# Will this change to a Trainium2 kernel pass its check?

The kernel runs 3 model parts in a row (vith, stable3, phimoe) on the 8 cores of one Trainium2 chip. It is written with Tile and Bass and kept as a source tree under src/, which a build step joins into one file. The check builds it, runs it in the instruction-level simulator with the race detector on, and compares the outputs with a reference. The source before the change passes.

## The change

~~~diff
--- a/src/phimoe/load.py
+++ b/src/phimoe/load.py
@@ -6,11 +6,11 @@
     return [Load(w, *((w[:, :, n * c.FF:(n + 1) * c.FF], rows_of(env.ins["phimoe_" + name][e, :, :])) for n, name in enumerate(("w_gate", "w_up"))))]
 def down(env):
     env.w_down3, loads = {}, []
-    rows = [env.ins["phimoe_w_down"][e, :, :].rearrange("(j m) d -> m j d", m=c.FT) for e in range(c.EXPERTS)]
+    rows = [env.ins["phimoe_w_down"][e, :, :].rearrange("(j m) d -> j m d", m=c.FT) for e in range(c.EXPERTS)]
     for n in range(4):
         for e in range(c.EXPERTS):
             w = env.w_down3[e, n] = env.place("phimoe.w_down", 4 * e + n)
-            loads.append(Load(w, *((w[64 * (m % 2):64 * (m % 2) + 64, m // 2, :], rows[e][m, :, n * 512:(n + 1) * 512]) for m in range(c.FT))))
+            loads.append(Load(w, *((w[64 * odd:64 * odd + 64, 0:4 - odd, :], rows[e][:, odd::2, n * 512:(n + 1) * 512]) for odd in range(2))))
     return loads
 def gates(env):
     g = env.gates = env.place("phimoe.gates")
--- a/src/schedule.py
+++ b/src/schedule.py
@@ -19,7 +19,7 @@
     env.arena = Arena(sbuf, psum, bufs, SBUF_BYTES)
     print("arena peak", env.arena.peak)
     env.stream, env.rank0, env.moves = Stream(env), Rank0(env), {}
-    env.x1, env.x1_parts, env.h2T_all, env.hidT, env.got, env.y0, env.got_mix, env.got3, env.w_in = {}, {}, {}, {}, {}, {}, {}, {}, {}
+    env.x1, env.x1_parts, env.h2T_all, env.hidT, env.got, env.y0, env.got_mix, env.got3, env.w_in, env.mixT = ({} for _ in range(10))
     with tc.manual_schedule(engines={PE, ACT, DVE, POOL}):
         begin(env)
         vith(env)
@@ -50,14 +50,13 @@
         ln2.clear(env, g)
     bias = fold.Bias(env, (attend.MIX, 0, 1)).steps()
     attn.run(env, bias[0:5])
-    for g in c.GROUPS:
-        oproj.begin(env, g)
+    oproj.begin(env, c.Z)
     for n in range(3):
         oproj.piece(env, c.Z, n)
+    oproj.begin(env, c.R)
     h2 = ln2.normalize(env, c.Z)
     oproj.piece(env, c.R, 0)
     ln2.turned(env, c.Z, h2)
-    down.open_exchanges(env, c.Z)
     ln2.keep(env, c.Z)
     oproj.piece(env, c.R, 1)
     oproj.piece(env, c.R, 2)
@@ -65,13 +64,15 @@
     for step in bias[5:]:
         step()
     warm.pe(env, 10, 2)
-    up.run(env, c.Z, [lambda: ln2.turned(env, c.R, h2), lambda: ln2.keep(env, c.R)], fold.weight_steps(env),
+    weights = fold.weight_steps(env)
+    up.run(env, c.Z, [lambda: ln2.turned(env, c.R, h2), lambda: ln2.keep(env, c.R)], weights[0:6],
            lambda last: env.stream.start(moe_load.up(env, 0), after=last))
+    down.open_exchanges(env, c.Z)
     lm_hand.open_exchanges(env)
     down.open_exchanges(env, c.R)
     layer.begin(env)
     sums = reduce.Reduce(env, c.Z, (0, 1, 2))
-    down.run(env, c.Z, [lambda m=m: sums.begin(m) for m in range(3)])
+    down.run(env, c.Z, [lambda m=m: sums.begin(m) for m in range(3)], weights[6:])
     up.run(env, c.R)
     moe.prepare(env)
     for m in range(3):
--- a/src/stable3/fold.py
+++ b/src/stable3/fold.py
@@ -3,7 +3,6 @@
 from src.common.env import F32
 from src.stable3 import config as c
 OP = mybir.AluOpType
-ACT = mybir.ActivationFunctionType
 STRIP = 32
 def columns(env):
     b = env.b_cols = env.place("stable3.b_cols")
@@ -30,6 +29,6 @@
     return [lambda k=k: _weight(env, k) for k in range(c.KT)]
 def _weight(env, k):
     lo, hi, gain = env.w_lo[:, :, k, :], env.w_hi[:, :, k, :], env.consts.column
-    env.nc.scalar.activation(lo, lo, ACT.Copy, scale=gain("stable3_g_a", k))
+    env.nc.vector.tensor_scalar_mul(lo, lo, gain("stable3_g_a", k))
     env.nc.vector.scalar_tensor_tensor(lo, hi, gain("stable3_g_a", c.KT + k), lo, op0=OP.mult, op1=OP.add)
 
--- a/src/vith/attn.py
+++ b/src/vith/attn.py
@@ -1,5 +1,5 @@
 from concourse import mybir
-from src.common import attend, mm, turn
+from src.common import attend, mm
 from src.common.env import BF16
 from src.common.exchange import Exchange
 from src.vith import config as c
@@ -37,29 +37,18 @@
         attend.weights(env, env.pT[self.g][:, first:first + n, j, :], ps[:], c.SCALE)
 class Mix:
     def __init__(self, env, g):
-        self.env, self.g, self.rows = env, g, {}
-        self.sendA, self.sendB = env.place(g.buf("mixA")), env.place(g.buf("mixB"))
+        self.env, self.g, self.rows = env, g, env.place(g.buf("mix"))
     def values(self, n):
         env, pT = self.env, self.env.pT[self.g]
-        ps = env.bank((attend.MIX, attend.SCORES[0])[n % 2], [128, c.HEADS, c.HD + 1], name="mix")
+        ps = env.bank((attend.MIX, *attend.SCORES[0:1], attend.SCORES[1])[n % 3], [128, c.HEADS, c.HD + 1], name="mix")
         for h in range(c.HEADS):
             mm.group(env, ps[:, h, :], [(pT[:, h, j, n * 128:(n + 1) * 128], env.v[:, j, h, :]) for j in range(c.TILES)])
-        rows = self.rows[n] = env.place("vith.mix", n % 3)
-        attend.divide(env, rows[:].rearrange("p (h e) -> p h e", h=c.HEADS), ps[:], c.HEADS, c.HD)
-    def turn(self, n):
-        env, rows = self.env, self.rows[n]
-        pA, pB = (env.bank(attend.SCORES[1] + x, [128, 128], BF16, "mixT") for x in range(2))
-        turn.block(env, pA[:], rows[:, 0:128])
-        turn.block(env, pB[0:32, :], rows[:, 128:160])
-        own = slice(16 * n, 16 * n + 16)
-        mm.copy(env, "act", self.sendA[:, :, own], pA[:].rearrange("p (s b) -> p s b", b=16))
-        mm.copy(env, "dve", self.sendB[:, :, own], pB[0:32, :].rearrange("p (s b) -> p s b", b=16))
+        attend.divide(env, self.rows[:, n, :].rearrange("p (h e) -> p h e", h=c.HEADS), ps[:], c.HEADS, c.HD)
     def send(self):
-        self.env.moves[self.g, "mix"].send(("rearrange", self.sendA, "R p S j -> S p R j", {}),
-                                           ("rearrange", self.sendB, "R (x b) S j -> S (R b) x j", {"b": 16}))
+        self.env.moves[self.g, "mix"].scatter(self.rows, "R (S b) i f -> S (i b) R f", b=16)
 def open_exchange(env, g):
-    env.got_mix[g] = env.place(g.buf("gotA")), env.place(g.buf("gotB"))
-    env.moves[g, "mix"] = Exchange(env, *env.got_mix[g])
+    env.got_mix[g] = env.place(g.buf("got_mix"))
+    env.moves[g, "mix"] = Exchange(env, env.got_mix[g])
 def run(env, fillers):
     env.pT = {}
     z0, z1, r = Unit(env, c.Z, (0,)), Unit(env, c.Z, (1,)), Unit(env, c.R, (0, 1))
@@ -76,19 +65,16 @@
     z.values(0)
     r.rows()
     z.values(1)
-    for n in range(4):
+    back[0]()
+    z.values(2)
+    back[1]()
+    z.values(3)
+    z.send()
+    for n in range(2, 6):
         back[n]()
-        z.turn(n)
-        if n < 2:
-            z.values(n + 2)
-    z.send()
-    back[4]()
-    back[5]()
     mm.load_table(env, ACT.Gelu_apprx_tanh)
     m = Mix(env, c.R)
     m.values(0)
     m.values(1)
-    m.turn(0)
-    m.turn(1)
     m.send()
 
--- a/src/vith/down.py
+++ b/src/vith/down.py
@@ -6,13 +6,16 @@
     env.got[g] = [env.place(g.buf("got"), m) for m in range(3)]
     for m, (_, width) in enumerate(c.cuts()):
         env.moves[g, "down", m] = Exchange(env, env.got[g][m][:, :, 0:width])
-def run(env, g, between=()):
+def run(env, g, between=(), fillers=()):
+    fillers = list(fillers)
     for m, (at, width) in enumerate(c.cuts()):
         part = env.place(g.buf("part"), m)
         for n in range(g.tiles):
             ps = env.bank(BANKS[(g.tiles * m + n) % 3], [128, width], name="down")
             mm.group(env, ps[:], [(env.hidT[g][:, f, n * 128:(n + 1) * 128], env.w_down[:, f, at:at + width]) for f in range(c.FT)])
             mm.copy(env, "act" if n % 2 else "dve", part[:, n, 0:width], ps[:])
+            if fillers:
+                fillers.pop(0)()
         env.moves[g, "down", m].scatter(part[:, :, 0:width], "R (S b) i d -> S (R b) i d", b=16)
         if m < len(between):
             between[m]()
--- a/src/vith/load.py
+++ b/src/vith/load.py
@@ -10,13 +10,11 @@
     loads.insert(3, Load(b, *((b[:, n * 160:(n + 1) * 160], env.ins["vith_b_" + x][:].unsqueeze(0)) for n, x in enumerate("qkv"))))
     return loads
 def rest(env):
-    w_o = env.ins["vith_w_o"][:, :].rearrange("(r f) d -> r f d", r=8)
-    A, B = env.w_oA, env.w_oB = env.place("vith.w_oA"), env.place("vith.w_oB")
+    w_o = env.w_o = env.place("vith.w_o")
     env.b_o, env.b_down = env.place("vith.b_o"), env.place("vith.b_down")
     env.w_up, env.w_down = env.place("vith.w_up"), env.place("vith.w_down")
     return [
-        Load(A, (A[:], w_o[:, 0:128, :].rearrange("r p d -> p r d"))),
-        Load(B, *((B[16 * r:16 * r + 16, :, :], w_o[r, 128:160, :].rearrange("(x b) d -> b x d", b=16)) for r in range(8))),
+        Load(w_o, (w_o[:], rows_of(env.ins["vith_w_o"]))),
         Load(env.b_o, (env.b_o[:], env.ins["vith_b_o"][:].unsqueeze(0))),
         Load(env.b_down, (env.b_down[:], env.ins["vith_b_down"][:].partition_broadcast(64))),
         Load(env.w_up, (env.w_up[:], rows_of(env.ins["vith_w_up"]))),
--- a/src/vith/oproj.py
+++ b/src/vith/oproj.py
@@ -1,13 +1,21 @@
+from src.common import mm, turn
+from src.common.env import BF16
 from src.vith import config as c
 def begin(env, g):
+    mixT, got = env.place(g.buf("mixT")), env.got_mix[g][:].rearrange("t r f -> t (r f)")
+    for half in range(2):
+        n = c.KT // 2
+        ps = env.bank(6 + half, [128, n, g.own], BF16, "mixT")
+        for k in range(n):
+            turn.block(env, ps[:, k, :], turn.features(got, c.KT, half * n + k))
+        mm.copy(env, "act" if half else "dve", mixT[:, half * n:half * n + n, :], ps[:])
+    env.mixT[g] = mixT
     env.x1[g] = [env.bank((0 if g is c.Z else 3) + n, [g.own, width], name="x1") for n, (_, width) in enumerate(c.cuts())]
 def piece(env, g, n):
-    nc, (gotA, gotB), (at, width) = env.nc, env.got_mix[g], c.cuts()[n]
+    nc, (at, width) = env.nc, c.cuts()[n]
     out, cols = env.x1[g][n][:], slice(at, at + width)
     nc.tensor.matmul(out, env.consts.ones[0:1, 0:g.own], env.b_o[:, cols], start=True, stop=False)
     nc.tensor.matmul(out, env.consts.ident[0:g.own, 0:g.own], env.x_own[g][:, cols], start=False, stop=False)
-    for r in range(8):
-        nc.tensor.matmul(out, gotA[:, r, :], env.w_oA[:, r, cols], start=False, stop=False)
-    for x in range(2):
-        nc.tensor.matmul(out, gotB[:, x, :], env.w_oB[:, x, cols], start=False, stop=x == 1)
+    for k in range(c.KT):
+        nc.tensor.matmul(out, env.mixT[g][:, k, :], env.w_o[:, k, cols], start=False, stop=k == c.KT - 1)
 
--- a/src/vith/plan.py
+++ b/src/vith/plan.py
@@ -10,9 +10,7 @@
     Buf("vith.qk", (P, 320), BF16, "vith.qkv", "vith.qkv", 3),
     Buf("vith.v", (P, c.TILES, c.HEADS, c.HD + 1), BF16, "vith.qkv", "vith.attn.r"),
     Buf("vith.qkT", (P, 4, c.TOKENS), BF16, "start", "vith.attn.r"),
-    Buf("vith.mix", (P, 160), BF16, "vith.attn.z", "vith.attn.r", 3),
-    Buf("vith.w_oA", (P, 8, c.DIM), BF16, "start", "vith.oproj.r"),
-    Buf("vith.w_oB", (P, 2, c.DIM), BF16, "start", "vith.oproj.r"),
+    Buf("vith.w_o", (P, c.KT, c.DIM), BF16, "start", "vith.oproj.r"),
     Buf("vith.b_o", (1, c.DIM), BF16, "start", "vith.oproj.r"),
     Buf("vith.b_down", (64, c.DIM), BF16, "start", "vith.up.z"),
     Buf("vith.w_up", (P, c.KT, c.FF), BF16, "start", "vith.up.r"),
@@ -25,10 +23,9 @@
     turned = at("ln2") if g is c.Z else "vith.up.z"
     return (
         Buf(g.buf("pT"), (P, c.HEADS, c.TILES, g.tokens), BF16, "vith.attn.z", at("attn")),
-        Buf(g.buf("mixA"), (P, 8, g.own), BF16, at("attn"), at("oproj")),
-        Buf(g.buf("mixB"), (32, 8, g.own), BF16, at("attn"), at("oproj")),
-        Buf(g.buf("gotA"), (P, 8, g.own), BF16, "start", at("oproj")),
-        Buf(g.buf("gotB"), (P, 2, g.own), BF16, "start", at("oproj")),
+        Buf(g.buf("mix"), (P, g.tiles, 160), BF16, at("attn"), at("oproj")),
+        Buf(g.buf("got_mix"), (g.own, 8, 160), BF16, "start", at("oproj")),
+        Buf(g.buf("mixT"), (P, c.KT, g.own), BF16, "vith.oproj.z", at("oproj")),
         Buf(g.buf("x_own"), (g.own, c.DIM), BF16, "start", at("oproj")),
         Buf(g.buf("x1_hi"), (P, c.DIM), BF16, "vith.attn.z", at("reduce")),
         Buf(g.buf("x1_lo"), (P, c.DIM), BF16, "vith.attn.z", at("reduce")),
~~~

## Review

Nothing has been printed yet beyond the change itself. This read of src/schedule.py opens the main order of the kernel: where do the moved calls of oproj.begin, down.open_exchanges and the fold steps stand relative to the other stages?

~~~text
$ cat -n src/schedule.py | sed -n '1,80p'
1	import concourse.bass as bass
2	from concourse import mybir
3	from src.common import attend, consts, warm
4	from src.common.arena import Arena
5	from src.common.consts import Consts
6	from src.common.rank0 import Rank0
7	from src.common.stream import Stream
8	from src.phimoe import config as mc, hand as moe_hand, layer as moe, load as moe_load, plan as moe_plan, route
9	from src.stable3 import fold, hand as lm_hand, layer, load as lm_load, oproj as lm_oproj, plan as lm_plan, reduce as lm_reduce
10	from src.vith import attn, config as c, down, front, ln2, load, oproj, plan, reduce, up
11	PE, ACT, DVE, POOL = (getattr(mybir.EngineType, name) for name in ("PE", "Activation", "DVE", "Pool"))
12	SBUF_BYTES = 205 * 1024
13	def run(env, stack):
14	    tc, nc = env.tc, env.nc
15	    bufs = consts.BUFFERS + warm.BUFFERS + plan.BUFFERS + lm_plan.BUFFERS + moe_plan.BUFFERS
16	    sbuf = stack.enter_context(tc.tile_pool(name="arena", bufs=1))
17	    psum = stack.enter_context(tc.tile_pool(name="banks", bufs=1, space=bass.MemoryType.PSUM))
18	    env.small = stack.enter_context(tc.tile_pool(name="small", bufs=4))
19	    env.arena = Arena(sbuf, psum, bufs, SBUF_BYTES)
20	    print("arena peak", env.arena.peak)
21	    env.stream, env.rank0, env.moves = Stream(env), Rank0(env), {}
22	    env.x1, env.x1_parts, env.h2T_all, env.hidT, env.got, env.y0, env.got_mix, env.got3, env.w_in = {}, {}, {}, {}, {}, {}, {}, {}, {}
23	    with tc.manual_schedule(engines={PE, ACT, DVE, POOL}):
24	        begin(env)
25	        vith(env)
26	        stable3(env)
27	        phimoe(env)
28	def begin(env):
29	    env.consts = k = Consts(env)
30	    warm.begin(env)
31	    env.stream.start([k.columns_load(0)] + load.first(env) + [k.columns_load(1)] + lm_load.qkv(env) + load.rest(env) + lm_load.rest(env)
32	                     + moe_load.gates(env))
33	    load.own_rows(env)
34	    env.qkT = env.place("vith.qkT")
35	    attend.pad(env, env.qkT, 2)
36	    k.make_columns(0)
37	    warm.pe(env, 22, 7)
38	    front.begin(env)
39	def constants(env):
40	    env.consts.rest()
41	    env.consts.make_columns(1)
42	    fold.columns(env)
43	    for g in c.GROUPS:
44	        attn.open_exchange(env, g)
45	    route.constants(env)
46	def vith(env):
47	    front.run(env, constants)
48	    for g in c.GROUPS:
49	        ln2.open_exchanges(env, g)
50	        ln2.clear(env, g)
51	    bias = fold.Bias(env, (attend.MIX, 0, 1)).steps()
52	    attn.run(env, bias[0:5])
53	    for g in c.GROUPS:
54	        oproj.begin(env, g)
55	    for n in range(3):
56	        oproj.piece(env, c.Z, n)
57	    h2 = ln2.normalize(env, c.Z)
58	    oproj.piece(env, c.R, 0)
59	    ln2.turned(env, c.Z, h2)
60	    down.open_exchanges(env, c.Z)
61	    ln2.keep(env, c.Z)
62	    oproj.piece(env, c.R, 1)
63	    oproj.piece(env, c.R, 2)
64	    h2 = ln2.normalize(env, c.R)
65	    for step in bias[5:]:
66	        step()
67	    warm.pe(env, 10, 2)
68	    up.run(env, c.Z, [lambda: ln2.turned(env, c.R, h2), lambda: ln2.keep(env, c.R)], fold.weight_steps(env),
69	           lambda last: env.stream.start(moe_load.up(env, 0), after=last))
70	    lm_hand.open_exchanges(env)
71	    down.open_exchanges(env, c.R)
72	    layer.begin(env)
73	    sums = reduce.Reduce(env, c.Z, (0, 1, 2))
74	    down.run(env, c.Z, [lambda m=m: sums.begin(m) for m in range(3)])
75	    up.run(env, c.R)
76	    moe.prepare(env)
77	    for m in range(3):
78	        sums.finish(m)
79	    warm.pe(env, 8, 3)
80	    lm_hand.run(env, env.y0[c.Z][0:c.Z.own, :], (6, 7))
~~~

The read showed that oproj.begin ran for both groups before the first piece, and that down.open_exchanges for Z stood before up.run. It showed the order of the stages but nothing about where tiles lie. How does src/common/arena.py give addresses to the buffers?

~~~text
$ cat -n src/common/arena.py | sed -n '1,80p'
1	import random
2	from dataclasses import dataclass
3	from concourse import mybir
4	from src.common import clock
5	BANK = 2048
6	GRAIN = 64
7	@dataclass(frozen=True)
8	class Buf:
9	    name: str
10	    shape: tuple
11	    dtype: object
12	    first: str
13	    last: str
14	    copies: int = 1
15	    @property
16	    def bytes(self):
17	        n = mybir.dt.size(self.dtype)
18	        for d in self.shape[1:]:
19	            n *= d
20	        return -(-n // GRAIN) * GRAIN
21	    @property
22	    def life(self):
23	        return clock.at(self.first), clock.at(self.last)
24	def _fit(bufs):
25	    placed, offsets = [], {}
26	    for b in bufs:
27	        size, (lo, hi) = b.bytes * b.copies, b.life
28	        assert lo <= hi, f"{b.name}: lives backwards"
29	        at = 0
30	        for o, n in sorted((o, n) for o, n, (s, e) in placed if s <= hi and lo <= e):
31	            if at + size <= o:
32	                break
33	            at = max(at, o + n)
34	        placed.append((at, size, (lo, hi)))
35	        offsets[b.name] = at
36	    return offsets, max(o + n for o, n, _ in placed)
37	def solve(bufs, limit):
38	    rng = random.Random(1)
39	    by_size = sorted(bufs, key=lambda b: (-b.bytes * b.copies, b.name))
40	    best = _fit(by_size)
41	    for _ in range(400):
42	        if best[1] <= limit:
43	            break
44	        best = min(best, _fit(sorted(by_size, key=lambda b: -b.bytes * b.copies * rng.uniform(0.5, 2))), key=lambda f: f[1])
45	    assert best[1] <= limit, f"the buffers need {best[1]} bytes of {limit}"
46	    return best
47	class Arena:
48	    def __init__(self, sbuf, psum, bufs, limit):
49	        self.sbuf, self.psum = sbuf, psum
50	        self.bufs = {b.name: b for b in bufs}
51	        assert len(self.bufs) == len(bufs), "two buffers of one name"
52	        self.offsets, self.peak = solve(bufs, limit)
53	        self.count = 0
54	    def place(self, name, copy=0):
55	        b = self.bufs[name]
56	        assert 0 <= copy < b.copies
57	        self.count += 1
58	        label = f"{name.replace('.', '_')}_{self.count}"
59	        return self.sbuf.tile(list(b.shape), b.dtype, name=label, tag=label, offset=self.offsets[name] + copy * b.bytes)
60	    def bank(self, first, shape, dtype, name="ps"):
61	        self.count += 1
62	        label = f"{name}_{self.count}"
63	        return self.psum.tile(list(shape), dtype, name=label, tag=label, offset=first * BANK)
~~~

The arena gives bytes by declared lifetime through _fit at lines 24 to 36, with the order by size tried first, and place makes a tile at that offset. The oproj change adds turn.block and turn.features. What do these functions of src/common/turn.py do with their input and with the order of the columns?

~~~text
$ cat -n src/common/turn.py | sed -n '1,60p'
1	def block(env, out, x):
2	    rows = x.shape[0]
3	    env.nc.tensor.transpose(out, x, env.consts.ident[:rows, :rows])
4	def features(x, tiles, k):
5	    return x.rearrange("t (p k) -> t k p", k=tiles)[:, k, :]
~~~

src/common/turn.py lines 4 and 5 split features as p then k with k fastest, so the weight rows must do the same. Which banks do MIX and SCORES of src/common/attend.py name?

~~~text
$ cat -n src/common/attend.py | sed -n '1,75p'
1	from concourse import mybir
2	from src.common import mm, turn
3	from src.common.env import BF16, F32
4	OP = mybir.AluOpType
5	AX = mybir.AxisListType
6	ACT = mybir.ActivationFunctionType
7	ROW = 96
8	SCORES, WEIGHTS, ROWS, MIX = (0, 2), (4, 5), 6, 7
9	def pad(env, qkT, heads):
10	    env.nc.gpsimd.memset(qkT[64:128, :, :], 0.0)
11	    env.nc.gpsimd.memset(qkT[ROW:ROW + 1, heads:2 * heads, :], 1.0)
12	def row_max(env, out, scores):
13	    axis = AX.XY if len(scores.shape) == 3 and out.shape[-1] == 1 else AX.X
14	    env.nc.vector.tensor_reduce(out, scores, axis=axis, op=OP.max)
15	def max_to_row(env, ps, m):
16	    env.nc.tensor.matmul(ps, m, env.consts.neg_ident[:], start=True, stop=True)
17	def weights(env, out, scores, scale):
18	    env.nc.scalar.activation(out, scores, ACT.Exp, scale=scale)
19	def divide(env, out, ps, heads, width):
20	    inv = env.small.tile([128, heads, 1], F32, name="inv")
21	    env.nc.vector.reciprocal(inv[:], ps[:, :, width:width + 1])
22	    env.nc.vector.tensor_mul(out, ps[:, :, 0:width], inv[:].to_broadcast([128, heads, width]))
23	def weave(fronts, backs):
24	    total, done = len(fronts), 0
25	    for n, back in enumerate(backs):
26	        while done < total and done * len(backs) <= n * total:
27	            fronts[done]()
28	            done += 1
29	        back()
30	    for front in fronts[done:]:
31	        front()
~~~

The weights come through Load; what do rows_of and the Load lists in src/vith/load.py look like, and which k and p order do they use?

~~~text
$ cat -n src/vith/load.py | sed -n '1,45p'
1	from src.common.stream import Load
2	from src.vith import config as c
3	def rows_of(w):
4	    return w[:, :].rearrange("(p k) n -> p k n", p=128)
5	def first(env):
6	    env.x = [env.place("vith.x", i) for i in range(c.TILES)]
7	    loads = [Load(x, (x[:], env.ins["vith_x"][i * 128:(i + 1) * 128, :])) for i, x in enumerate(env.x)]
8	    w, b = env.w_qkv, env.b_qkv = env.place("vith.w_qkv"), env.place("vith.b_qkv")
9	    loads.insert(2, Load(w, *((w[:, n, :, :], rows_of(env.ins["vith_w_" + x])) for n, x in enumerate("qkv"))))
10	    loads.insert(3, Load(b, *((b[:, n * 160:(n + 1) * 160], env.ins["vith_b_" + x][:].unsqueeze(0)) for n, x in enumerate("qkv"))))
11	    return loads
12	def rest(env):
13	    w_o = env.ins["vith_w_o"][:, :].rearrange("(r f) d -> r f d", r=8)
14	    A, B = env.w_oA, env.w_oB = env.place("vith.w_oA"), env.place("vith.w_oB")
15	    env.b_o, env.b_down = env.place("vith.b_o"), env.place("vith.b_down")
16	    env.w_up, env.w_down = env.place("vith.w_up"), env.place("vith.w_down")
17	    return [
18	        Load(A, (A[:], w_o[:, 0:128, :].rearrange("r p d -> p r d"))),
19	        Load(B, *((B[16 * r:16 * r + 16, :, :], w_o[r, 128:160, :].rearrange("(x b) d -> b x d", b=16)) for r in range(8))),
20	        Load(env.b_o, (env.b_o[:], env.ins["vith_b_o"][:].unsqueeze(0))),
21	        Load(env.b_down, (env.b_down[:], env.ins["vith_b_down"][:].partition_broadcast(64))),
22	        Load(env.w_up, (env.w_up[:], rows_of(env.ins["vith_w_up"]))),
23	        Load(env.w_down, (env.w_down[:], rows_of(env.ins["vith_w_down"]))),
24	    ]
25	def own_rows(env):
26	    core = env.nc.sync.partition_id()
27	    rows = env.ins["vith_x"][:, :].rearrange("(i s b) d -> i s b d", s=8, b=16)
28	    env.x_own = {}
29	    for g in c.GROUPS:
30	        env.x_own[g] = env.place(g.buf("x_own"))
31	        for n in range(g.tiles):
32	            env.nc.sync.dma_start(out=env.x_own[g][16 * n:16 * n + 16, :], in_=rows[g.first + n, core, :, :])
~~~

src/vith/load.py line 4 splits p then k fastest, matching turn.py line 5. The w_down3 change keeps the layout in the tile and loads it in 2 strided pieces, even and odd m, in place of c.FT pieces of 64 rows. Where is w_down3 read, and what are the values FT, KT, EXPERTS and FF in the configs?

~~~text
$ grep -rnE 'w_down3|^(FT|KT|FF|EXPERTS|DIM|TILES|HEADS|HD|TOKENS|QKV|D|FT) *[=,]|phimoe\.w_down|odd' src
src/stable3/config.py:1:TOKENS, DIM, HALF = 512, 2560, 1280
src/stable3/config.py:2:TILES, KT = 4, HALF // 128
src/stable3/config.py:3:HEADS, HD, ROPE = 4, 80, 10
src/vith/config.py:2:TOKENS, DIM = 768, 1280
src/vith/config.py:3:TILES, KT = TOKENS // 128, DIM // 128
src/vith/config.py:4:HEADS, HD = 2, 80
src/vith/config.py:5:QKV = 3 * HEADS * HD
src/vith/config.py:6:FF, FT = 640, 5
src/vith/front.py:22:        ps = [env.bank(TURN[first // 4 + odd], [128, len(ks) // 2, 256], BF16, "hT") for odd in range(2)]
src/phimoe/config.py:1:TOKENS, DIM, KT = 256, 2048, 16
src/phimoe/config.py:2:EXPERTS, FF = 2, 448
src/phimoe/config.py:6:FT = 7
src/phimoe/expert.py:23:    for odd in range(2):
src/phimoe/expert.py:24:        rows, n = slice(64 * odd, 64 * odd + 64), 4 - odd
src/phimoe/expert.py:25:        nc.scalar.activation(silu[rows, 0:n, :], ps[0:64, odd::2, :], ACT.Silu)
src/phimoe/expert.py:26:        nc.vector.tensor_mul(hid[rows, 0:n, :], silu[rows, 0:n, :], ps[64:128, odd::2, :])
src/phimoe/expert.py:34:            env.nc.tensor.matmul(ps[e * c.CHUNK:(e + 1) * c.CHUNK, :], hid[rows, q, :], env.w_down3[e, n][rows, q, :], start=q == 0, stop=q == 3)
src/phimoe/plan.py:9:    Buf("phimoe.w_down", (P, 4, c.DIM // 4), BF16, "phimoe.hand", "phimoe.down", 4 * c.EXPERTS),
src/phimoe/load.py:8:    env.w_down3, loads = {}, []
src/phimoe/load.py:12:            w = env.w_down3[e, n] = env.place("phimoe.w_down", 4 * e + n)
~~~

src/phimoe/expert.py lines 23 to 34 use the same odd and even halves. Open hazards: shared banks 6 and 7, the fold order and lifetimes. Which banks and engines do normalize, turned and keep use in src/vith/ln2.py, and which reads stand behind the new oproj.begin for R?

~~~text
$ cat -n src/vith/ln2.py | sed -n '1,80p'
1	from src.common import mm, norm, turn
2	from src.common.env import BF16
3	from src.common.exchange import Exchange
4	from src.vith import config as c
5	def normalize(env, g):
6	    mean, rstd = norm.stats_of(env, [[x[:] for x in env.x1[g]]], c.EPS)
7	    h2 = env.place(g.buf("h2"))
8	    shift = norm.shift_of(env, mean, rstd)
9	    for n, (at, width) in enumerate(c.cuts()):
10	        out, x = h2[:, at:at + width], env.x1[g][n][:]
11	        if n == 0:
12	            norm.apply(env, "act", out, x, rstd, shift)
13	        else:
14	            norm.normalize(env, out, x, mean, rstd)
15	    return h2
16	def open_exchanges(env, g):
17	    env.h2T_all[g] = [env.place(g.buf("h2T_all"), x) for x in range(2)]
18	    for x in range(2):
19	        env.moves[g, "h2T", x] = Exchange(env, env.h2T_all[g][x])
20	def turned(env, g, h2):
21	    n = c.KT // 2
22	    for x in range(2):
23	        h2T = env.place(g.buf("h2T"), x)
24	        ps = [env.bank(bank, [128, n, g.own], BF16, "h2T") for bank in (6 if g is c.Z else 2, 7)]
25	        for k in range(n):
26	            turn.block(env, ps[k % 2][:, k, :], turn.features(h2, c.KT, n * x + k))
27	        for k in range(n):
28	            norm.gain_bias(env, "act" if k % 2 else "dve", h2T[:, k, :], ps[k % 2][:, k, :],
29	                           env.consts.column("vith_g_m", n * x + k), env.consts.column("vith_b_m", n * x + k))
30	        env.moves[g, "h2T", x].gather(h2T, "R p k j -> S p R k j")
31	def keep(env, g):
32	    hi, lo = env.x1_parts[g]
33	    for n, (at, width) in enumerate(c.cuts()):
34	        cols = (slice(0, g.own), slice(at, at + width))
35	        mm.copy(env, "act", hi[cols], env.x1[g][n][:])
36	        env.nc.vector.tensor_sub(lo[cols], env.x1[g][n][:], hi[cols])
37	    own = slice(0, g.own)
38	    env.nc.vector.tensor_add(lo[own, :], lo[own, :], env.b_down[own, :])
39	def clear(env, g):
40	    env.x1_parts[g] = env.place(g.buf("x1_hi")), env.place(g.buf("x1_lo"))
41	    for part in env.x1_parts[g]:
42	        for row in (32, 64):
43	            if row >= g.own:
44	                env.nc.gpsimd.memset(part[row:row * 2, :], 0.0)
~~~

The moved weight steps write w_lo in place. Where is w_lo read or written in src?

~~~text
$ grep -rnE 'w_lo|w_hi|env\.got\b|scatter\(|w_in\b' src
src/stable3/plan.py:5:    Buf("stable3.w_lo", (P, 3, c.KT, c.WIDTH), BF16, "start", "stable3.first"),
src/stable3/plan.py:6:    Buf("stable3.w_hi", (P, 3, c.KT, c.WIDTH), BF16, "start", "vith.down.z"),
src/stable3/fold.py:25:            w = (env.w_lo, env.w_hi)[k // c.KT][:, n, k % c.KT, :]
src/stable3/fold.py:32:    lo, hi, gain = env.w_lo[:, :, k, :], env.w_hi[:, :, k, :], env.consts.column
src/stable3/load.py:5:    env.w_lo, env.w_hi = env.place("stable3.w_lo"), env.place("stable3.w_hi")
src/stable3/load.py:7:    for half, w in enumerate((env.w_lo, env.w_hi)):
src/stable3/qkv.py:16:            self.last = env.nc.tensor.matmul(ps[n][:], env.h3T[self.i][:, k, :], env.w_lo[:, n, k, :], start=False, stop=k == c.KT - 1)
src/stable3/oproj.py:20:    env.moves["o3", half, side].scatter(part, "R (S b) i d -> S (R b) i d", b=16)
src/schedule.py:22:    env.x1, env.x1_parts, env.h2T_all, env.hidT, env.got, env.y0, env.got_mix, env.got3, env.w_in = {}, {}, {}, {}, {}, {}, {}, {}, {}
src/common/exchange.py:21:    def scatter(self, src, pattern, **sizes):
src/vith/down.py:6:    env.got[g] = [env.place(g.buf("got"), m) for m in range(3)]
src/vith/down.py:8:        env.moves[g, "down", m] = Exchange(env, env.got[g][m][:, :, 0:width])
src/vith/down.py:16:        env.moves[g, "down", m].scatter(part[:, :, 0:width], "R (S b) i d -> S (R b) i d", b=16)
src/vith/reduce.py:18:            env.nc.tensor.matmul(self.ps[m][:], env.consts.window(i, g.own), env.got[g][m][:, i, 0:width], start=False, stop=i == g.tiles - 1)
src/phimoe/expert.py:18:    nc, w = env.nc, env.w_in[e][:].rearrange("p k (j m) -> p k m j", m=c.FT)
src/phimoe/expert.py:36:def scatter(env, back, y, n, i, bank):
src/phimoe/layer.py:26:            ps = expert.scatter(env, env.back, y, n, i, 2 + (2 * n + i) % 4)
src/phimoe/layer.py:30:            env.moves["y2", n // 2].scatter(part, "R (S b) i d -> S (R b) i d", b=16)
src/phimoe/plan.py:7:    Buf("phimoe.w_in.0", (P, c.KT, 2 * c.FF), BF16, "vith.up.z", "phimoe.up"),
src/phimoe/plan.py:8:    Buf("phimoe.w_in.1", (P, c.KT, 2 * c.FF), BF16, "stable3.first", "phimoe.up"),
src/phimoe/spill.py:14:                    ps, out = expert.scatter(env, back, y, n, i, 7), env.extra[:, i, n * 512:(n + 1) * 512]
src/phimoe/load.py:5:    w = env.w_in[e] = env.place(f"phimoe.w_in.{e}")
~~~

The search for w_lo found readers in qkv.py line 16 and fold.py lines 25 and 32. plan.py line 6 ends w_hi at vith.down.z. Which stable3 tiles start after that stage and could lie on w_hi?

~~~text
$ cat -n src/stable3/plan.py | sed -n '1,60p'
1	from src.common.arena import Buf
2	from src.common.env import BF16, F32, P
3	from src.stable3 import config as c
4	BUFFERS = (
5	    Buf("stable3.w_lo", (P, 3, c.KT, c.WIDTH), BF16, "start", "stable3.first"),
6	    Buf("stable3.w_hi", (P, 3, c.KT, c.WIDTH), BF16, "start", "vith.down.z"),
7	    Buf("stable3.b_cols", (P, 2 * c.KT, 32), BF16, "start", "vith.up.z"),
8	    Buf("stable3.bias", (P, 3 * c.WIDTH), BF16, "start", "stable3.first"),
9	    Buf("stable3.w_o", (P, 3, c.DIM), BF16, "start", "phimoe.hand"),
10	    Buf("stable3.trig", (P, 2, c.TILES, c.ROPE), BF16, "start", "stable3.first"),
11	    Buf("stable3.zn", (c.OWN, c.HALF), BF16, "stable3.hand", "stable3.hand"),
12	    Buf("stable3.zT", (P, c.KT // 2, c.OWN), BF16, "stable3.hand", "stable3.hand", 2),
13	    Buf("stable3.zT_all", (P, 8, c.KT // 2, c.OWN), BF16, "vith.up.z", "stable3.qkv", 2),
14	    Buf("stable3.hT", (P, c.KT, P), BF16, "stable3.hand", "stable3.first", c.TILES),
15	    Buf("stable3.qk", (P, 2 * c.HEADS, c.HD), BF16, "stable3.qkv", "stable3.first", 4),
16	    Buf("stable3.turned", (P, 4, 2 * c.HEADS, c.ROPE), BF16, "stable3.qkv", "stable3.first", 2),
17	    Buf("stable3.v", (P, c.TILES, c.HEADS, c.HD + 1), BF16, "vith.down.z", "stable3.attn"),
18	    Buf("stable3.qkT", (P, 2 * c.HEADS, c.TOKENS), BF16, "vith.down.z", "stable3.attn"),
19	    Buf("stable3.pT", (P, c.HEADS, c.PT[-1]), BF16, "stable3.first", "stable3.attn"),
20	    Buf("stable3.mix", (P, c.WIDTH), BF16, "stable3.first", "stable3.attn", 2),
21	    Buf("stable3.mixT", (P, 3, c.TOKENS), BF16, "vith.down.z", "phimoe.hand"),
22	    Buf("stable3.part.0", (P, 2, c.DIM // 2), BF16, "stable3.first", "phimoe.hand", 2),
23	    Buf("stable3.got.0", (P, 2, c.DIM // 2), BF16, "vith.up.r", "phimoe.hand", 2),
24	    Buf("stable3.part.1", (P, 2, c.DIM // 2), BF16, "stable3.attn", "stable3.reduce", 2),
25	    Buf("stable3.got.1", (P, 2, c.DIM // 2), BF16, "stable3.first", "stable3.reduce", 2),
26	    Buf("stable3.y1.0", (P, c.DIM), BF16, "stable3.first", "phimoe.reduce"),
27	    Buf("stable3.y1.1", (P, c.DIM), BF16, "stable3.reduce", "phimoe.reduce"),
28	)
~~~

Does src/stable3/layer.py begin, which stands before down.run, place tiles or read w_lo at that point?

~~~text
$ cat -n src/stable3/layer.py | sed -n '1,50p'
1	from concourse import mybir
2	from src.common import attend, mm
3	from src.stable3 import attn, hand, oproj, qkv
4	from src.stable3 import config as c
5	ACT = mybir.ActivationFunctionType
6	OUT = (4, 5, 6, 7)
7	def begin(env):
8	    env.v3, env.qkT3 = env.place("stable3.v"), env.place("stable3.qkT")
9	    env.nc.gpsimd.memset(env.v3[:, :, :, c.HD:c.HD + 1], 1.0)
10	    attend.pad(env, env.qkT3, c.HEADS)
11	    env.pT3, env.mixT3 = env.place("stable3.pT"), env.place("stable3.mixT")
12	    env.nc.gpsimd.memset(env.mixT3[64:128, 2, :], 0.0)
13	    env.nc.gpsimd.memset(env.w_o3[64:128, 2, :], 0.0)
14	    env.y1 = {}
15	def first_half(env, filler):
16	    hand.begin_spread(env)
17	    t = [qkv.Tile(env, i, banks) for i, banks in enumerate(((0, 1, 2), (3, 4, 5), (6, 7, 0), (7, 1, 0)))]
18	    for x in range(2):
19	        for i in range(2):
20	            hand.spread(env, i, x, "act" if i else "dve")
21	        for i in range(2):
22	            for n in range(3):
23	                t[i].products(n, x)
24	                if x == 1:
25	                    t[i].evacuate(n)
26	                    if n == 1:
27	                        t[i].rope()
28	    mm.load_table(env, ACT.Exp)
29	    for i in (2, 3):
30	        for x in range(2):
31	            hand.spread(env, i, x, "act" if i == 3 else "dve")
32	    for n in range(3):
33	        t[2].products(n)
34	        t[2].evacuate(n)
35	    t[0].turn(1, "dve")
36	    t[1].turn(2, "act")
37	    u0, u1 = attn.units(env, 0)
38	    for step in u0.fronts() + u1.fronts():
39	        step()
40	    filler()
41	    u0.rows()
42	    u1.rows(3)
43	    t[2].rope()
44	    for n, backs in enumerate(zip(u0.backs(), u1.backs())):
45	        t[3].products(n)
46	        for back in backs:
47	            back()
48	        t[3].evacuate(n)
49	    t[3].products(2)
50	    m = [attn.Mix(env, i) for i in range(2)]
~~~

layer.py line 11 places stable3.pT, declared from stable3.first, before down.run, and weights[6:] then still read w_hi, declared to vith.down.z, so both may share bytes while pT is already placed. Where in lib/concourse/tile.py are offset tiles, slot waits, releases and reads of dead tiles handled?

~~~text
$ grep -rnE 'offset: |offset=N|same bytes|at an offset|explicit offset|dead tile|last use|first write|already released|share.* bytes' lib/concourse/tile.py
(library or docs, not printed)
~~~

The search in tile.py pointed to line 94 on the first write into a pool tile. Which lines around line 94 say how slots of tiles that share bytes are handed over?

~~~text
$ cat -n lib/concourse/tile.py | sed -n '60,139p'
(library or docs, not printed)
~~~

The lines read in tile.py do not settle the pT hazard. No line printed the peak. The encoding of the partition pattern (i b), the slot rule for offset tiles and the barrier code were not shown. Does the changed kernel build, run without races and match the reference?

## Verdict

1. The change sends the attention rows unturned, turns them after receipt, merges w_oA and w_oB, puts the first half of the weight fold on DVE, delays some of it into down.run, and loads each w_down3 tile in 2 strided pieces instead of 7.
2. Layout: load.py line 4 and turn.py line 5 both split features as p then k, so w_o and mixT agree. own_rows line 27 orders rows as (i b) per core, as the new scatter does. In w_down3, odd::2 keeps row 7j+m in the same half and column.
3. Banks: attend.py line 8 gives ROWS 6, MIX 7. The mixT banks 6 and 7 are copied in emitted order before ln2.py line 24 takes them.
4. Fold: weights[6:] run within the 12 groups of down.run, before qkv.py line 16 reads w_lo. plan.py line 6 keeps w_hi to vith.down.z.
5. The heaviest risk is stable3.pT, placed at layer.py line 11 before those reads of w_hi. Its first write likely comes later, so it likely comes out safe.
6. Still open: the encoding of (i b), the barrier code and the exact peak; all weighed as likely harmless.

Forecast: passes.

## The check

~~~text
tile_stack_vith_stable3_phimoe.py: 44 modules, 1483 lines
Relative error of output 0 in the simulator: 3.467e-03
Relative error of output 1 in the simulator: 5.079e-03
Relative error of output 2 in the simulator: 6.134e-03
1 passed
~~~

## What the pass rests on

The check passed with three relative errors of at most 6.134e-03, so no hazard fired. A bank choice is a candidate: mixT of R is made while x1 of Z still waits for ln2.normalize and ln2.keep. What are the exact lines of the changed oproj.py that choose the banks for mixT and x1, and in which order do they stand?

~~~text
$ cat -n src/vith/oproj.py | sed -n '1,25p'
1	from src.common import mm, turn
2	from src.common.env import BF16
3	from src.vith import config as c
4	def begin(env, g):
5	    mixT, got = env.place(g.buf("mixT")), env.got_mix[g][:].rearrange("t r f -> t (r f)")
6	    for half in range(2):
7	        n = c.KT // 2
8	        ps = env.bank(6 + half, [128, n, g.own], BF16, "mixT")
9	        for k in range(n):
10	            turn.block(env, ps[:, k, :], turn.features(got, c.KT, half * n + k))
11	        mm.copy(env, "act" if half else "dve", mixT[:, half * n:half * n + n, :], ps[:])
12	    env.mixT[g] = mixT
13	    env.x1[g] = [env.bank((0 if g is c.Z else 3) + n, [g.own, width], name="x1") for n, (_, width) in enumerate(c.cuts())]
14	def piece(env, g, n):
15	    nc, (at, width) = env.nc, c.cuts()[n]
16	    out, cols = env.x1[g][n][:], slice(at, at + width)
17	    nc.tensor.matmul(out, env.consts.ones[0:1, 0:g.own], env.b_o[:, cols], start=True, stop=False)
18	    nc.tensor.matmul(out, env.consts.ident[0:g.own, 0:g.own], env.x_own[g][:, cols], start=False, stop=False)
19	    for k in range(c.KT):
20	        nc.tensor.matmul(out, env.mixT[g][:, k, :], env.w_o[:, k, cols], start=False, stop=k == c.KT - 1)
~~~

The bank lines of oproj.py are read beside this. In the changed schedule, where do oproj.begin for R, ln2.normalize for Z and ln2.keep for Z stand relative to each other?

~~~text
$ cat -n src/schedule.py | sed -n '46,80p'
46	def vith(env):
47	    front.run(env, constants)
48	    for g in c.GROUPS:
49	        ln2.open_exchanges(env, g)
50	        ln2.clear(env, g)
51	    bias = fold.Bias(env, (attend.MIX, 0, 1)).steps()
52	    attn.run(env, bias[0:5])
53	    oproj.begin(env, c.Z)
54	    for n in range(3):
55	        oproj.piece(env, c.Z, n)
56	    oproj.begin(env, c.R)
57	    h2 = ln2.normalize(env, c.Z)
58	    oproj.piece(env, c.R, 0)
59	    ln2.turned(env, c.Z, h2)
60	    ln2.keep(env, c.Z)
61	    oproj.piece(env, c.R, 1)
62	    oproj.piece(env, c.R, 2)
63	    h2 = ln2.normalize(env, c.R)
64	    for step in bias[5:]:
65	        step()
66	    warm.pe(env, 10, 2)
67	    weights = fold.weight_steps(env)
68	    up.run(env, c.Z, [lambda: ln2.turned(env, c.R, h2), lambda: ln2.keep(env, c.R)], weights[0:6],
69	           lambda last: env.stream.start(moe_load.up(env, 0), after=last))
70	    down.open_exchanges(env, c.Z)
71	    lm_hand.open_exchanges(env)
72	    down.open_exchanges(env, c.R)
73	    layer.begin(env)
74	    sums = reduce.Reduce(env, c.Z, (0, 1, 2))
75	    down.run(env, c.Z, [lambda m=m: sums.begin(m) for m in range(3)], weights[6:])
76	    up.run(env, c.R)
77	    moe.prepare(env)
78	    for m in range(3):
79	        sums.finish(m)
80	    warm.pe(env, 8, 3)
~~~

oproj.py line 8 puts mixT in banks 6 and 7 while line 13 puts x1 of Z in banks 0 to 2, and schedule.py lines 56 to 60 make mixT of R before normalize and keep of Z. If mixT moves to banks 0 and 1, does the build still find an order?

Banks 6 and 7 keep mixT of R off banks 0 and 1, where x1 of Z lives until ln2.keep for Z at schedule.py line 60. With mixT in banks 0 and 1, the PE transposes of oproj.begin for R at line 56 must wait for the readers of x1 in keep. Those DVE and ACT readers stand in the manual order behind the DVE and ACT copies at oproj.py line 11, which wait for the same transposes. The waits close a cycle, so the scheduler should refuse the kernel.

~~~diff
--- a/src/vith/oproj.py
+++ b/src/vith/oproj.py
@@ -5,7 +5,7 @@
     mixT, got = env.place(g.buf("mixT")), env.got_mix[g][:].rearrange("t r f -> t (r f)")
     for half in range(2):
         n = c.KT // 2
-        ps = env.bank(6 + half, [128, n, g.own], BF16, "mixT")
+        ps = env.bank(half, [128, n, g.own], BF16, "mixT")
         for k in range(n):
             turn.block(env, ps[:, k, :], turn.features(got, c.KT, half * n + k))
         mm.copy(env, "act" if half else "dve", mixT[:, half * n:half * n + n, :], ps[:])
~~~

Deadlock at the build: Tile's scheduler reports that the first mixT tile of group R waits for the slot of x1 in bank 0, with its release in ln2.keep for Z behind it; the 8 cores never run.

~~~text
tile_stack_vith_stable3_phimoe.py: 44 modules, 1483 lines
E   concourse.bass_interp.DeadlockException: Deadlock detected!
E   Tile phimoe_w_down_354_2970 (needed by I-5121, InstRemoteWaitInc from src/common/stream.py:12) is waiting for a slot of tag 'phimoe_w_down_354' (without tag= or offset=, a tile's tag is its name) of pool 'arena' (bufs=1); live tiles on the bytes of that tag's free slots: stable3_w_lo_16_127.
E   Tile phimoe_w_down_348_2964 (needed by I-5115, InstRemoteWaitInc from src/common/stream.py:12) is waiting for a slot of tag 'phimoe_w_down_348' (without tag= or offset=, a tile's tag is its name) of pool 'arena' (bufs=1); live tiles on the bytes of that tag's free slots: stable3_w_lo_16_127.
E   Tile phimoe_w_down_352_2968 (needed by I-5119, InstRemoteWaitInc from src/common/stream.py:12) is waiting for a slot of tag 'phimoe_w_down_352' (without tag= or offset=, a tile's tag is its name) of pool 'arena' (bufs=1); live tiles on the bytes of that tag's free slots: stable3_w_lo_16_127.
E   Tile phimoe_w_down_350_2966 (needed by I-5117, InstRemoteWaitInc from src/common/stream.py:12) is waiting for a slot of tag 'phimoe_w_down_350' (without tag= or offset=, a tile's tag is its name) of pool 'arena' (bufs=1); live tiles on the bytes of that tag's free slots: stable3_w_lo_16_127.
E   Tile mixT_139_955 (needed by I-956, InstMatmult from src/common/turn.py:3) is waiting for a slot of tag 'mixT_139' (without tag= or offset=, a tile's tag is its name) of pool 'banks' (bufs=1); live tiles on the bytes of that tag's free slots: x1_135_915.
E   If tiles on the same bytes must be live at the same time, give one of them other bytes, for example with offset= or a larger ring window.
Core 0 deadlocked waiting for tile slot phimoe_w_down_354_2970 (space=SB, bytes=524288, tag=Some("phimoe_w_down_354_arena_95")) in I-5121
Core 0 deadlocked waiting for tile slot phimoe_w_down_348_2964 (space=SB, bytes=524288, tag=Some("phimoe_w_down_348_arena_95")) in I-5115
Core 0 deadlocked waiting for tile slot phimoe_w_down_352_2968 (space=SB, bytes=524288, tag=Some("phimoe_w_down_352_arena_95")) in I-5119
Core 0 deadlocked waiting for tile slot phimoe_w_down_350_2966 (space=SB, bytes=524288, tag=Some("phimoe_w_down_350_arena_95")) in I-5117
Core 0 deadlocked waiting for tile slot mixT_139_955 (space=PSUM, bytes=262144, tag=Some("mixT_139_banks_98")) in I-956
(cores stuck: [0]; every core's waits and its program are in check.log)
1 failed
~~~

## Why

In the changed src/vith/oproj.py, line 8 puts mixT in banks 6 and 7, while line 13 puts x1 of Z in banks 0 to 2. src/schedule.py makes mixT of R at line 56, before ln2.keep reads x1 of Z at line 60. With mixT in banks 0 and 1, the build deadlocked: mixT_139 waited for a slot where x1_135 was live, while keep's ACT and DVE readers stood behind line 11's copies of R's transposes. That run bears out the bank choice. The other parts of the change passed together, and no run isolates them.

In these runs, the kernel failed where mixT of R was to be written in a bank of x1 of Z ahead of keep's reads of it, and held where turned mix blocks were written in other banks or before x1 of Z.

Read before the verdict: src/schedule.py:1-80, src/common/arena.py:1-80, src/common/turn.py:1-60, src/common/attend.py:1-75, src/vith/load.py:1-45, src/vith/ln2.py:1-80, src/stable3/plan.py:1-60, src/stable3/layer.py:1-50, lib/concourse/tile.py:60-139.
